# Will this change to a Trainium2 kernel pass its check?

The kernel runs 3 model parts in a row (starcoder3, gmlpb, pe) on the 8 cores of one Trainium2 chip. It is written with Tile and Bass and kept as a source tree under src/, which a build step joins into one file. The check builds it, runs it in the instruction-level simulator with the race detector on, and compares the outputs with a reference. The source before the change passes.

## The change

~~~diff
--- a/src/common/arena.py
+++ b/src/common/arena.py
@@ -1,7 +1,7 @@
 SIZES = {
     "w_q": 9216, "w_kv": 12288, "w_dn": 36864, "x": 6144, "x_own": 3072, "xr": 3840, "mix_own": 768, "bo": 768, "w_up": 36864, "h": 24576, "h4": 6144,
     "mix_": 6144, "h2_": 6144, "w_o": 18432, "q": 3840, "k": 1280, "kv_own": 768, "kv_all": 4096, "kv": 2048, "kv4": 512,
-    "part0": 5120, "recv": 8192, "hid_own": 7680, "res": 7680, "part1": 5120, "x2rows": 6144, "cos_raw": 640, "cos_wide": 1280, "sin_raw": 640, "sin_wide": 1280, "p_cos_raw": 192, "p_cos_wide": 768, "p_sin_raw": 192, "p_sin_wide": 768, "q_raw": 768,
+    "part0": 5120, "recv": 8192, "came": 8192, "part_e": 1024, "hid_own": 7680, "res": 6144, "res4": 1536, "part1": 5120, "x2rows": 6144, "cos_raw": 640, "cos_wide": 1280, "sin_raw": 640, "sin_wide": 1280, "p_cos_raw": 192, "p_cos_wide": 768, "p_sin_raw": 192, "p_sin_wide": 768, "q_raw": 768,
     "g_in0_": 12288, "g_in1_": 12288, "g_out": 12288, "side": 4096, "gx": 1024, "gh": 512, "gate": 3072, "raw": 1024, "gated": 3072, "gt": 1536,
     "g_s": 3072, "b_s": 3072, "b_out": 1024, "b_in": 1024, "xb": 2048, "gy": 2048, "pos_rows": 1024, "pos_turn": 1024, "pos": 512,
     "pos_s": 512, "b_pos": 32, "gst": 32,
@@ -20,18 +20,23 @@
 END = I + 6144
 PLACES = (
     stack(A, "w_q0", "w_q1", "w_kv") | stack(A, "w_dn")
-    | stack(B, "x0", "x1", "x2", "x3", "x_own", "cos_raw", "cos_wide", "sin_raw", "sin_wide") | stack(B, "w_up") | stack(B, "g_in1_0", "g_in1_1", "p_qkv", "p_fold", "hp") | stack(B, "p_dn", "p_h2", "p_recv")
+    | stack(B, "w_up") | stack(B, "came1", "came2", "came3", "p_qkv", "p_fold", "hp") | {"p_part": B + 24576}
     | stack(C, "h", "h4") | stack(C, "h2_0", "h2_1", "h2_2", "h2_3", "h2_4")
-    | stack(C, "g_s0", "b_s0", "b_out0", "b_in0", "gh", "pos_s", "gt") | stack(C + 12288, "gate", "raw0", "raw1", "raw2", "xb", "gy0", "g_s1", "b_s1", "b_out1", "b_in1")
-    | stack(C, "px", "ph_own", "pqk", "pv", "p_mix", "p_xb", "p_xn", "p_h2own", "p_y", "p_ls_a", "p_b_o", "p_ls_m", "p_b_down", "p_hid")
-    | stack(D, "mix_0", "mix_1", "mix_2", "mix_3", "mix_4", "w_o") | stack(D, "g_in0_0", "g_in0_1", "g_out0", "side0", "side1", "side2")
-    | stack(D, "p_o", "p_up") | stack(D, "p_all") | stack(D + 36864, "p_x2", "p_xd")
-    | stack(F, "q", "k", "kv_own", "kv_all", "kv", "kv4") | stack(F, "part0", "recv", "p_m") | stack(G, "xr", "bo")
-    | stack(G, "hid_own") | stack(H, "res") | stack(H, "part1", "gst0", "gst1") | stack(I, "x2rows")
-    | stack(I, "pos_rows0", "pos_rows1", "pos_turn0", "pos_turn1", "b_pos0", "b_pos1", "q_raw") | stack(I, "mix_own0", "mix_own1", "mix_own2", "mix_own3") | stack(G + 4608, "p_cos_raw", "p_cos_wide", "p_sin_raw", "p_sin_wide")
+    | stack(C, "g_s0", "b_s0", "b_out0", "b_in0", "gh", "pos_s", "gt")
+    | stack(C + 12288, "gate", "raw0", "raw1", "raw2", "xb", "gy0", "g_s1", "b_s1", "b_out1", "b_in1")
+    | stack(C, "px", "ph_own", "pqk", "pv", "p_mix", "p_xb", "p_xn", "p_h2own", "p_y", "p_ls_a", "p_b_o", "p_ls_m", "p_hid", "p_h2")
+    | stack(D, "mix_0", "mix_1", "mix_2", "mix_3", "mix_4", "w_o") | stack(D + 30720, "x_own", "cos_raw", "cos_wide", "sin_raw", "sin_wide")
+    | stack(D, "g_in0_0", "g_in0_1", "g_out0", "side0", "side1", "side2") | stack(D, "p_o", "p_up", "p_dn", "p_recv") | stack(D, "p_all")
+    | stack(F, "q", "k", "kv_own", "kv_all", "kv", "kv4") | stack(F, "part0", "recv", "p_m", "gst0", "gst1")
+    | stack(G, "xr", "bo") | stack(G, "hid_own") | stack(G + 4608, "p_cos_raw", "p_cos_wide", "p_sin_raw", "p_sin_wide")
+    | stack(H, "res", "res4") | stack(H, "part1", "part_e") | stack(I, "x2rows")
+    | stack(I, "pos_rows0", "pos_rows1", "pos_turn0", "pos_turn1", "b_pos0", "b_pos1", "q_raw") | stack(I, "mix_own0", "mix_own1", "mix_own2", "mix_own3")
 )
-SAME = {"mix_own4": "kv_own", "x4": "mix_4", "xb2": "p_m", "gated": "gate", "gx": "gt", "gy1": "b_out1", "p_part": "px", "g_out1": "g_out0",
-        "mixg0": "raw0", "mixg1": "raw1", "p_low": "p_xb", "p_raw": "p_xn", "p_t": "p_xn"}
+SAME = {
+    "x0": "mix_0", "x1": "mix_1", "x2": "mix_2", "x3": "mix_3", "x4": "mix_4", "mix_own4": "kv_own", "xb2": "p_m", "gated": "gate", "gx": "gt",
+    "gy1": "b_out1", "mixg0": "raw0", "mixg1": "raw1", "g_in1_0": "g_in0_0", "g_in1_1": "g_in0_1", "g_out1": "g_out0", "came4": "came1",
+    "came5": "came2", "p_low": "p_xb", "p_raw": "p_xn", "p_t": "p_xn", "p_b_down": "p_b_o",
+}
 class Arena:
     def __init__(self, cx, pool):
         self.cx, self.pool = cx, pool
--- a/src/gmlpb/flow.py
+++ b/src/gmlpb/flow.py
@@ -6,11 +6,9 @@
     vec = weights.vectors(cx, arena, b)
     position.bias(cx, sums, vec["b_s"])
     return vec
-def run(cx, arena, work, psum, tail, b, x, vec, pos, w, loads, middle=None):
-    return block(cx, arena, work, psum, b, x, vec, pos, *w, tail, tail.at[f"{c.L}g_a{b}"], tail.at[f"{c.L}b_a{b}"], loads, middle)
-def block(cx, arena, work, psum, b, x, vec, pos, w_in, w_out, table, gain, bias, loads, middle):
-    nc = cx.nc
-    h = expand.enter(cx, arena, work, psum, x, table, gain, bias)
+def block(cx, arena, work, psum, b, x, vec, pos, w, table, loads, middle=None):
+    nc, (w_in, w_out) = cx.nc, w
+    h = expand.enter(cx, arena, work, psum, x, table, table.at[f"{c.L}g_a{b}"], table.at[f"{c.L}b_a{b}"])
     sides = [arena.tile(f"side{n}", [P, c.KEYS, c.WIDE], BF16) for n in range(c.SIDES)]
     raws = [arena.tile(f"raw{n}", [c.TOK, c.WIDE], BF16) for n in range(c.SIDES)]
     stats = arena.tile(f"gst{b}", [P, c.KEYS, 2], F32)
@@ -31,17 +29,18 @@
     nc.gpsimd.tensor_tensor(xb[:], x, vec["b_out"][:], op=ALU.add)
     if middle:
         middle()
-    cx.fill(8)
+    cx.fill(1.6)
     pos_s, means = side.scaled(cx, arena, work, pos, stats[:])
-    center = side.center(cx, work, psum, pos_s, means)
+    center, last = side.center(cx, work, psum, pos_s, means)
+    loads(last)
     gated = arena.tile("gated", [c.TOK, c.HALF], BF16)
     gt = arena.tile("gt", [P, c.HALF // P, c.TOK], BF16)
-    for n in range(c.SIDES):
-        last = side.mix(cx, arena, psum, n, pos_s, sides[n], center, vec["g_s"], vec["b_s"], gated)
-        if n == c.SIDES - 1:
-            loads(last)
-            cx.quiet()
-        contract.turn(cx, psum, gated, gt, n)
+    for n in range(c.SIDES + 1):
+        if n < c.SIDES:
+            side.mix(cx, arena, psum, n, pos_s, sides[n], center, vec["g_s"], vec["b_s"], gated)
+        if n > 0:
+            contract.turn(cx, psum, gated, gt, n - 1)
+    cx.quiet()
     y = arena.tile(f"gy{b}", [c.TOK, c.D], F32 if b == 0 else BF16)
     contract.out(cx, psum, gt, w_out, xb[:], y[:])
     return y[:]
--- a/src/gmlpb/side.py
+++ b/src/gmlpb/side.py
@@ -20,17 +20,16 @@
     return out, means
 def center(cx, work, psum, pos_s, means):
     ps = psum.tile([c.TOK, 2], F32, name="cen_ps", tag="tp")
-    linear.accumulate(cx, ps[:], [(pos_s[:, j, :], means[:, j, :]) for j in range(c.KEYS)])
+    last = linear.accumulate(cx, ps[:], [(pos_s[:, j, :], means[:, j, :]) for j in range(c.KEYS)])
     both = work.tile([c.TOK, 2], F32, name="cen2", tag="cen2")
     cx.nc.vector.tensor_copy(both[:], ps[:])
     out = work.tile([c.TOK, 1], F32, name="cen", tag="cen")
     cx.nc.vector.tensor_tensor(out[:], both[:, 0:1], both[:, 1:2], op=ALU.add)
-    return out
+    return out, last
 def mix(cx, arena, psum, n, pos_s, side, center, gain, bias, out):
     ps = psum.tile([c.TOK, c.WIDE], F32, name="mixg_ps", tag="mm")
-    last = linear.accumulate(cx, ps[:], [(pos_s[:, j, :], side[:, j, :]) for j in range(c.KEYS)])
+    linear.accumulate(cx, ps[:], [(pos_s[:, j, :], side[:, j, :]) for j in range(c.KEYS)])
     t = arena.tile(f"mixg{n % 2}", [c.TOK, c.WIDE], BF16)
     cx.nc.vector.scalar_tensor_tensor(t[:], ps[:], center[:], gain[:, c.block(n)], op0=ALU.subtract, op1=ALU.mult)
     cx.nc.vector.tensor_tensor(out[:, c.block(n)], t[:], bias[:, c.block(n)], op=ALU.add)
-    return last
 
--- a/src/pe/attention.py
+++ b/src/pe/attention.py
@@ -12,11 +12,11 @@
 def project(cx, arena, work, psum, h, w, bias):
     def turned(i):
         ps = psum.tile([P, c.T], F32, name="pqk_ps", tag="mm")
-        last = linear.accumulate(cx, ps[:], [(w[:, k, c.cols(i)], h[:, :, k, :]) for k in range(c.HALF)])
+        linear.accumulate(cx, ps[:], [(w[:, k, c.cols(i)], h[:, :, k, :]) for k in range(c.HALF)])
         raw = arena.tile("p_raw", [P, c.T], BF16, i * 2 * c.T)
         cx.nc.scalar.activation(raw[:], ps[:], ACT.Identity, bias=bias[:, i : i + 1], scale=c.SCALE if i == 0 else 1.0)
-        return raw, last
-    raws, lasts = zip(*[turned(i) for i in range(3)])
+        return raw
+    raws = [turned(i) for i in range(3)]
     out = []
     for i in range(2):
         r = arena.tile("pqk", [P, c.T], BF16, i * 2 * c.T)
@@ -25,7 +25,7 @@
     v = arena.tile("pv", [P, c.TILES, P], BF16)
     ps = flip.flip(cx, psum, [raws[2][:, c.cols(t)] for t in range(c.TILES)])
     evac.copy(cx, v[:], ps[:])
-    return out[0], out[1], v, lasts[-1]
+    return out[0], out[1], v
 class Unit:
     def __init__(self, cx, work, psum, q, k, v, out, head, t):
         self.cx, self.work, self.psum, self.q, self.k, self.v, self.out, self.t = cx, work, psum, q, k, v, out, t
--- a/src/pe/flow.py
+++ b/src/pe/flow.py
@@ -29,30 +29,29 @@
         with phase(cx, "main", [h[:]], 1) as link:
             link.gather(h[:], own[:], "R p k n -> S p R k n")
         cx.quiet()
-        cx.fill(6)
-        q, k, v, last = attention.project(cx, arena, work, psum, h, self.fold, self.bias)
-        weights.rest(cx, arena, last)
+        cx.fill(4.8)
+        q, k, v = attention.project(cx, arena, work, psum, h, self.fold, self.bias)
         send_y()
         own = arena.tile("p_mix", [P, c.T], BF16)
         units = [attention.Unit(cx, work, psum, q, k, v, own, head, t) for head in range(c.HEADS) for t in range(c.TILES)]
         m = arena.tile("p_m", [P, CORES, c.TOK], BF16)
         with phase(cx, "main", [m[:]], 1) as link:
-            stagger.run(cx, units[:3], stagger.ATTENTION, 1.0)
-            cx.quiet()
-            stagger.run(cx, units[3:], stagger.ATTENTION, 1.0)
+            stagger.run(cx, units, stagger.ATTENTION, 0.8)
             link.deal(m[:], own[:], "R p (S n) -> S p R n")
         cx.quiet()
         xb = oproj.residual(cx, arena, y, vec)
-        cx.fill(4)
-        x2 = oproj.out(cx, arena, psum, m, xb, vec["ls_a"])
+        b_down = weights.vector(cx, arena, "b_down")
+        cx.fill(3.2)
+        oproj.out(cx, arena, psum, m, xb, vec["ls_a"])
+        x2 = xb
         h = arena.tile("p_h2", [P, CORES, c.CHUNKS, c.TOK], BF16)
         with phase(cx, "main", [h[:]], 1) as link:
             own = oproj.enter(cx, arena, work, psum, x2, self.table, self.at["g_m"], self.at["b_m"])
             link.gather(h[:], own[:], "R p k n -> S p R k n")
         cx.quiet()
-        xd = mlp.bias(cx, arena, x2, vec)
-        cx.fill(6)
-        self.mlp(h, xd, vec["ls_m"], drain)
+        mlp.bias(cx, x2, b_down, vec["ls_m"])
+        cx.fill(4.8)
+        self.mlp(h, x2, vec["ls_m"], drain)
     def mlp(self, h, xd, ls, drain):
         cx, arena, psum = self.cx, self.arena, self.psum
         hid = arena.tile("p_hid", [P, c.FCHUNKS, c.T], BF16)
--- a/src/pe/mlp.py
+++ b/src/pe/mlp.py
@@ -10,11 +10,9 @@
     seen = lambda f: hid[:, f, :].rearrange("p (t j) -> p j t", j=c.TILES)[:, j, :]
     linear.accumulate(cx, ps[:], [(seen(f), cx.t["p_dn"][:, f, c.block(n)]) for f in range(c.FCHUNKS)])
     evac.copy(cx, out, ps[:])
-def bias(cx, arena, x2, vec):
-    out = arena.tile("p_xd", [c.TOK, c.D], F32)
-    cx.nc.gpsimd.tensor_tensor(out[:], vec["b_down"][:], vec["ls_m"][:], op=ALU.mult)
-    cx.nc.gpsimd.tensor_tensor(out[:], out[:], x2[:], op=ALU.add)
-    return out
+def bias(cx, x2, b_down, ls):
+    cx.nc.gpsimd.tensor_tensor(b_down[:], b_down[:], ls[:], op=ALU.mult)
+    cx.nc.gpsimd.tensor_tensor(x2[:], x2[:], b_down[:], op=ALU.add)
 def total(cx, arena, psum, every, n, ls, xd, out):
     ps = psum.tile([c.TOK, c.WIDE], F32, name="ptot_ps", tag="mm")
     linear.accumulate(cx, ps[:], [(cx.t["eye"][: c.TOK, : c.TOK], every[:, r, c.block(n)]) for r in range(CORES)])
--- a/src/pe/oproj.py
+++ b/src/pe/oproj.py
@@ -8,13 +8,12 @@
         cx.nc.gpsimd.tensor_tensor(xb[:, c.block(n)], xb[:, c.block(n)], y, op=ALU.add)
     return xb
 def out(cx, arena, psum, m, xb, ls):
-    x2 = arena.tile("p_x2", [c.TOK, c.D], F32)
     for n in range(2):
         ps = psum.tile([c.TOK, c.WIDE], F32, name="po_ps", tag="mm")
         linear.accumulate(cx, ps[:], [(m[:, k, :], cx.t["p_o"][:, k, c.block(n)]) for k in range(c.CHUNKS)])
-        cx.nc.vector.tensor_tensor(x2[:, c.block(n)], ps[:], ls[:, c.block(n)], op=ALU.mult)
-        cx.nc.vector.tensor_tensor(x2[:, c.block(n)], x2[:, c.block(n)], xb[:, c.block(n)], op=ALU.add)
-    return x2
+        t = arena.tile("p_t", [c.TOK, c.WIDE], F32)
+        cx.nc.vector.tensor_tensor(t[:], ps[:], ls[:, c.block(n)], op=ALU.mult)
+        cx.nc.vector.tensor_tensor(xb[:, c.block(n)], xb[:, c.block(n)], t[:], op=ALU.add)
 def enter(cx, arena, work, psum, x2, table, gain, bias):
     xn = arena.tile("p_xn", [c.TOK, c.D], BF16)
     norm.whole(cx, work, xn[:], x2[:])
--- a/src/pe/weights.py
+++ b/src/pe/weights.py
@@ -30,9 +30,9 @@
         w = arena.tile(t, [P, k, width], BF16)
         cx.stream.load(w, [(w[:], chunked(cx, n))], after)
 def vectors(cx, arena):
-    out = {}
-    for n in ("ls_a", "b_o", "ls_m", "b_down"):
-        out[n] = arena.tile(f"p_{n}", [c.TOK, c.D], BF16)
-        spread(cx, out[n][:], cx.ins[c.L + n], c.TOK, cx.nc.sync)
+    return {n: vector(cx, arena, n) for n in ("ls_a", "b_o", "ls_m")}
+def vector(cx, arena, n):
+    out = arena.tile(f"p_{n}", [c.TOK, c.D], BF16)
+    spread(cx, out[:], cx.ins[c.L + n], c.TOK, cx.nc.sync)
     return out
 
--- a/src/schedule.py
+++ b/src/schedule.py
@@ -28,7 +28,6 @@
 def stages(cx, arena, keep, work, psum):
     consts.identity(cx, keep)
     star, tail = ColumnTable(cx, keep, psum, "star", STAR), ColumnTable(cx, keep, psum, "tail", TAIL)
-    star.load(cx.nc.gpsimd)
     s = State(cx, arena, keep, work, psum)
     pe = pflow.Flow(cx, arena, keep, work, psum)
     rows, pos, vec, w_in, w_out = {}, {}, {}, {}, {}
@@ -50,18 +49,20 @@
     def next_loads(after):
         w_in[1] = gweights.load_in(cx, arena, 1, after)
         pe.w = pweights.qkv(cx, arena, after)
-        w_out[1] = gweights.load_out(cx, arena, 1)
     def prepare(b):
         vec[b] = gflow.prepare(cx, arena, b, pos[b][1])
-    head.begin(s, lambda: star.flip())
+    head.begin(s, star)
     head.run(s, early_loads, early_flips)
     body.begin(s)
     behind = Behind(s)
     body.run(s, gmlp_loads, lambda: prepare(0))
     behind.pieces()
-    cx.fill(6)
-    x = gflow.run(cx, arena, work, psum, tail, 0, body.edge(s), vec[0], pos[0][0], (w_in[0], w_out[0]), next_loads)
+    cx.fill(3.5)
+    cx.quiet = behind.quiet
+    block = lambda b, x, *hooks: gflow.block(cx, arena, work, psum, b, x, vec[b], pos[b][0], (w_in[b], w_out[b]), tail, *hooks)
+    x = block(0, body.edge(s), next_loads)
+    w_out[1] = gweights.load_out(cx, arena, 1)
     prepare(1)
-    y = gflow.run(cx, arena, work, psum, tail, 1, x, vec[1], pos[1][0], (w_in[1], w_out[1]), lambda after: None, pe.fold_weights)
+    y = block(1, x, lambda after: pweights.rest(cx, arena, after), pe.fold_weights)
     pe.run(y, lambda: behind.send_tail(y), lambda: (behind.drain(), behind.store_tail()))
 
--- a/src/starcoder3/behind.py
+++ b/src/starcoder3/behind.py
@@ -6,23 +6,36 @@
     def __init__(self, s):
         self.s, self.cx = s, s.cx
         dram = lambda name, shape: self.cx.nc.dram_tensor(name, shape, BF16)
-        self.came = [dram(f"came{b}", [c.SHARE if b == 0 else c.ROWS, CORES, c.BLOCK]) for b in range(c.BLOCKS)]
         self.ready = [dram(f"ready{b}", [CORES, c.ROWS, c.BLOCK]) for b in range(c.BLOCKS)]
         self.tail = dram("ready_y1", [CORES, c.MAIN_ROWS, c.BLOCK])
-        outs = [d[:, :, :] for d in [*self.came, *self.ready, self.tail]] + [s.stats[4][:], s.h2[4][:], s.x2rows[c.MAIN_ROWS :]]
+        outs = [d[:, :, :] for d in [*self.ready, self.tail]] + [s.stats[4][:], s.h2[4][:], s.x2rows[c.MAIN_ROWS :]]
         s.far = self.link = standing(self.cx, "far", outs, len(outs))
-        self.parts, self.dealt, self.steps = {}, set(), [[] for _ in range(5)]
+        self.parts, self.came, self.past, self.steps = {}, {}, set(), [[], [], []]
     def pieces(self):
         add, s = self.cx.filler.add, self.s
+        block = lambda b, tiles: [add(1.6, lambda t=t: self.partial(b, t), lambda: b < 3 or b - 2 in self.past) for t in tiles]
+        whole = lambda b: add(0, lambda: self.steps[0].append(b))
+        add(0.3, lambda: body.normalize(s, 4))
+        block(1, range(c.MAIN))
+        add(0.3, lambda: body.flip(s, 4, self.link))
+        block(2, range(c.MAIN))
         for f in range(c.FCHUNKS):
             add(1.6, lambda f=f: body.up(s, 4, [f]))
-        for b in range(c.BLOCKS):
-            for i, t in enumerate([4] if b == 0 else range(c.TILES)):
-                add(1.6, lambda b=b, i=i, t=t: self.partial(b, i, t), lambda b=b: b < 2 or b - 2 in self.dealt)
-            add(0, lambda b=b: self.steps[0].append(b))
-        self.cx.quiet = self.quiet
+        for b in (1, 2, 0):
+            block(b, [4])
+            whole(b)
+        for b in range(3, c.BLOCKS):
+            block(b, range(c.TILES))
+            whole(b)
+    def open(self):
+        names = {0: "recv", 1: "came1", 2: "came2", 3: "came3"}
+        self.came = {b: self.s.arena.tile(n, [c.ROWS, CORES, c.BLOCK], BF16) for b, n in names.items()}
+        self.came |= {4: self.came[1], 5: self.came[2]}
+        self.near = standing(self.cx, "near", [self.came[b][:] for b in range(4)], c.BLOCKS)
     def quiet(self):
-        for i, step in reversed(list(enumerate((self.deal, self.fetch, self.total, self.rest, self.store)))):
+        if self.steps[0] and not self.came:
+            self.open()
+        for i, step in reversed(list(enumerate((self.deal, self.total, self.store)))):
             if self.steps[i]:
                 b = self.steps[i].pop(0)
                 step(b)
@@ -32,29 +45,26 @@
         while self.cx.filler.pieces or any(self.steps):
             self.cx.filler.drain()
             self.quiet()
-    def partial(self, b, i, t):
-        if i == 0:
-            self.parts[b] = self.s.arena.tile(f"part{(b + 1) % 2}", [P, c.TILES, c.BLOCK], BF16)
-        mlp.down(self.cx, self.s.psum, t, b, self.parts[b][:, i, :])
+    def partial(self, b, t):
+        if b not in self.parts:
+            name, tiles = ("part_e", 1) if b == 0 else (f"part{(b + 1) % 2}", c.TILES)
+            self.parts[b] = self.s.arena.tile(name, [P, tiles, c.BLOCK], BF16)
+        mlp.down(self.cx, self.s.psum, t, b, self.parts[b][:, 0 if b == 0 else t, :])
     def deal(self, b):
-        self.dealt.add(b)
+        came = self.came[b]
         if b == 0:
-            self.link.deal(self.came[0][:, :, :], self.parts[0][:, 0, :], "R (S q) n -> S q R n")
+            self.near.deal(came[c.MAIN_ROWS :], self.parts[0][:, 0, :], "R (S q) n -> S q R n")
         else:
-            self.link.deal(self.came[b][:, :, :], self.parts[b][:], "R (S q) t n -> S (t q) R n")
-    def fetch(self, b):
-        self.recv = self.s.arena.tile("recv", [c.ROWS, CORES, c.BLOCK], BF16)
-        self.cx.nc.sync.dma_start(out=self.recv[c.MAIN_ROWS if b == 0 else 0 :], in_=self.came[b][:, :, :])
+            self.near.deal(came[:], self.parts[b][:], "R (S q) t n -> S (t q) R n")
     def total(self, b):
+        self.past.add(b)
         x = self.s.flat[:, b * c.BLOCK : (b + 1) * c.BLOCK]
         if b == 0:
-            mlp.total(self.cx, self.s.psum, self.recv, x, slice(c.MAIN_ROWS, c.ROWS))
+            mlp.total(self.cx, self.s.psum, self.came[0], x, slice(c.MAIN_ROWS, c.ROWS))
         else:
-            mlp.total_on_dve(self.cx, self.recv, x)
+            mlp.total_on_dve(self.cx, self.came[b], x)
         src = self.ready[b]
         self.link.to_first(src[:, :, :], [src[r] for r in range(CORES)], x)
-    def rest(self, b):
-        pass
     def store(self, b):
         self.store_rows(0, self.ready[b], slice(b * c.BLOCK, (b + 1) * c.BLOCK))
     def store_rows(self, i, src, cols):
--- a/src/starcoder3/body.py
+++ b/src/starcoder3/body.py
@@ -44,15 +44,12 @@
     with phase(cx, "main", [s.recv[: c.MAIN_ROWS]], 1) as link:
         prepare()
         up(s, 2)
-        normalize(s, 4)
         for t in (0, 1):
             mlp.down(cx, s.psum, t, 0, part[:, t, :])
-        flip(s, 4, s.far)
         up(s, 3)
         for t in (2, 3):
             mlp.down(cx, s.psum, t, 0, part[:, t, :])
         link.deal(s.recv[: c.MAIN_ROWS], part[:, : c.MAIN, :], "R (S q) t n -> S (t q) R n")
-        cx.quiet()
     s.flat = s.x2rows[:].rearrange("p r n -> p (r n)")
 def edge(s):
     x = s.flat[:, : c.BLOCK]
--- a/src/starcoder3/head.py
+++ b/src/starcoder3/head.py
@@ -5,6 +5,7 @@
 from src.starcoder3 import config as c
 def begin(s, table):
     cx, arena = s.cx, s.arena
+    table.load(cx.nc.scalar)
     s.x = {0: ln_in.load(cx, arena, 0)}
     weights.queries(cx, arena)
     own = ln_in.load_own(cx, arena)
@@ -15,7 +16,7 @@
         s.x[t] = ln_in.load(cx, arena, t)
     alone = ln_in.alone_stats(cx, s.work, s.x[0])
     s.norms[0] = (*ln_in.finish(cx, s.work, alone, 1), 0)
-    s.take_table(*table())
+    s.take_table(*table.flip())
     norm_in(s, 0)
     s.own = own
 def rope_loads(s):
@@ -76,7 +77,7 @@
     every_x = s.keep.tile([P, c.MAIN, 2, 3 * 6], F32, name="every_x")
     every = arena.tile("kv_all", [P, CORES, 2, P], BF16)
     s.mixes = [arena.tile(f"mix_{t}", [P, CORES, c.HEADS, P], BF16) for t in range(c.TILES)]
-    with phase(cx, "main", [every_x[:], every[:]] + [m[:] for m in s.mixes[: c.MAIN]], 3 + c.MAIN, ring=48) as link:
+    with phase(cx, "main", [every_x[:], every[:]], 3, ring=56) as link:
         consts.rest(cx, s.keep)
         wides = rope_loads(s)
         first_queries(s, lambda: ln_in.share(link, every_x, ln_in.own_stats(cx, work, s.own)))
@@ -95,16 +96,18 @@
         fold_keys_values(s)
         oproj.residual(cx, arena)
         weights.out(cx, arena)
+        weights.up(cx, arena)
         all_queries(s, 2)
         flips(s, 3)
         rotate(s, 2)
         own_key_value(s, link, every)
+    with phase(cx, "main", [m[:] for m in s.mixes[: c.MAIN]], c.MAIN) as link:
         s.norms[4] = (*ln_in.finish(cx, work, ln_in.alone_stats(cx, work, s.x[4]), 1), 0)
         norm_in(s, 4)
         all_queries(s, 3)
         late_flips()
         rotate(s, 3)
-        weights.up(cx, arena, qkv.gathered(cx, arena, every))
+        qkv.gathered(cx, arena, every)
         for t in range(c.MAIN):
             qkv.rotate_key(cx, work, s.psum, t)
         last_tile(s)
--- a/src/starcoder3/ln_mid.py
+++ b/src/starcoder3/ln_mid.py
@@ -1,10 +1,11 @@
 from src.common import evac, flip, norm
 from src.common.base import BF16, P
 from src.starcoder3 import config as c
+from src.starcoder3 import oproj
 def normed(cx, work, t, stats):
     mean, rstd = norm.finish(cx, work, stats, P)
     xn = work.tile([P, c.COLS], BF16, name="xm", tag="xm", bufs=1)
-    norm.apply(cx, xn[:], cx.t["res"][:, t, :], mean, rstd)
+    norm.apply(cx, xn[:], oproj.of(cx, t), mean, rstd)
     return xn
 def flips(cx, work, psum, xn, table, gain, bias):
     ps = flip.flip(cx, psum, [xn[:, i * P : (i + 1) * P] for i in range(c.PARTS)])
--- a/src/starcoder3/oproj.py
+++ b/src/starcoder3/oproj.py
@@ -8,9 +8,12 @@
     xr, bo = arena.tile("xr", [P, c.TILES, c.COLS], BF16), arena.tile("bo", [P, c.COLS], BF16)
     cx.stream.load(xr, [(xr[:], cx.ins[c.L + "x"].rearrange("(t p) n -> p t n", p=P)[:, :, bass.ds(cx.rank * c.COLS, c.COLS)])])
     spread(cx, bo[:], cx.ins[c.L + "b_o"], P)
-    res = arena.tile("res", [P, c.TILES, c.COLS], F32)
+    arena.tile("res", [P, c.MAIN, c.COLS], F32)
+    arena.tile("res4", [P, c.COLS], F32)
     for t in range(c.TILES):
-        nc.gpsimd.tensor_tensor(res[:, t, :], xr[:, t, :], bo[:], op=ALU.add)
+        nc.gpsimd.tensor_tensor(of(cx, t), xr[:, t, :], bo[:], op=ALU.add)
+def of(cx, t):
+    return cx.t["res4"][:] if t == c.MAIN else cx.t["res"][:, t, :]
 def half(cx, psum, ps, m, i):
     ps = psum.tile([P, c.COLS], F32, name="o_ps", tag="mm") if i == 0 else ps
     w, n = cx.t["w_o"], CORES // 2
@@ -18,11 +21,11 @@
     linear.accumulate(cx, ps[:], pairs, start=i == 0, stop=i == 1)
     return ps
 def close(cx, ps, t, stats):
-    res = cx.t["res"][:, t, :]
+    res = of(cx, t)
     cx.nc.vector.tensor_tensor(res, ps[:], res, op=ALU.add)
     norm.chunk_stats(cx, stats, res)
 def row_share(cx, arena, t, b_down):
     xb = arena.tile("xb2", [P, c.COLS], BF16)
-    cx.nc.gpsimd.tensor_tensor(xb[:], cx.t["res"][:, t, :], b_down[:], op=ALU.add)
+    cx.nc.gpsimd.tensor_tensor(xb[:], of(cx, t), b_down[:], op=ALU.add)
     return xb
 
--- a/src/starcoder3/qkv.py
+++ b/src/starcoder3/qkv.py
@@ -29,7 +29,7 @@
 def gathered(cx, arena, every):
     kv = arena.tile("kv", [P, c.GROUP, 2, P], BF16)
     at = (cx.rank_on(cx.nc.vector) // c.GROUP) * c.GROUP
-    return cx.nc.vector.tensor_copy(kv[:], every[:, bass.ds(at, c.GROUP), :, :])
+    cx.nc.vector.tensor_copy(kv[:], every[:, bass.ds(at, c.GROUP), :, :])
 def rotate_key(cx, work, psum, t):
     raw = cx.t["kv4"][:, 0, :] if t == c.MAIN else cx.t["kv"][:, t, 0, :]
     rope.rotate(cx, work, psum, cx.t["k"][:, t, :], raw, cx.t["half_swap"], cx.t["cos"][:, c.cols(t)], cx.t["sin"][:, c.cols(t)])
--- a/src/starcoder3/weights.py
+++ b/src/starcoder3/weights.py
@@ -17,8 +17,8 @@
     cx.stream.load(w, [(w[:, :, : c.HD], chunked(cx, "w_k")), (w[:, :, c.HD :], chunked(cx, "w_v"))])
 def out(cx, arena):
     load(cx, arena, "w_o", [P, c.CHUNKS, c.COLS], "w_o", 2)
-def up(cx, arena, after):
-    load(cx, arena, "w_up", [P, c.CHUNKS, c.FCHUNKS * P], "w_up", 4, after)
+def up(cx, arena):
+    load(cx, arena, "w_up", [P, c.CHUNKS, c.FCHUNKS * P], "w_up", 4)
 def down(cx, arena, after=None):
     load(cx, arena, "w_dn", [P, c.FCHUNKS, c.D], "w_down", 3, after)
 
~~~

## Review

The diff moves many tiles in the arena and moves the deal links. What does src/common/arena.py hold before the change, in particular the bases A to I and stack?

~~~text
$ cat -n src/common/arena.py | sed -n '1,80p'
1	SIZES = {
2	    "w_q": 9216, "w_kv": 12288, "w_dn": 36864, "x": 6144, "x_own": 3072, "xr": 3840, "mix_own": 768, "bo": 768, "w_up": 36864, "h": 24576, "h4": 6144,
3	    "mix_": 6144, "h2_": 6144, "w_o": 18432, "q": 3840, "k": 1280, "kv_own": 768, "kv_all": 4096, "kv": 2048, "kv4": 512,
4	    "part0": 5120, "recv": 8192, "hid_own": 7680, "res": 7680, "part1": 5120, "x2rows": 6144, "cos_raw": 640, "cos_wide": 1280, "sin_raw": 640, "sin_wide": 1280, "p_cos_raw": 192, "p_cos_wide": 768, "p_sin_raw": 192, "p_sin_wide": 768, "q_raw": 768,
5	    "g_in0_": 12288, "g_in1_": 12288, "g_out": 12288, "side": 4096, "gx": 1024, "gh": 512, "gate": 3072, "raw": 1024, "gated": 3072, "gt": 1536,
6	    "g_s": 3072, "b_s": 3072, "b_out": 1024, "b_in": 1024, "xb": 2048, "gy": 2048, "pos_rows": 1024, "pos_turn": 1024, "pos": 512,
7	    "pos_s": 512, "b_pos": 32, "gst": 32,
8	    "p_qkv": 6144, "p_fold": 3072, "p_o": 16384, "p_up": 8192, "p_dn": 8192, "hp": 3072, "p_m": 768, "p_h2": 6144, "p_recv": 16384,
9	    "px": 1024, "ph_own": 384, "pqk": 1536, "pv": 768, "p_mix": 768, "p_xb": 4096, "p_x2": 4096, "p_xn": 2304, "p_h2own": 768,
10	    "p_hid": 3072, "p_part": 6144, "p_xd": 4096, "p_y": 2048, "p_all": 16384, "p_ls_a": 2048, "p_b_o": 2048, "p_ls_m": 2048, "p_b_down": 2048,
11	}
12	def size(name):
13	    return SIZES[name] if name in SIZES else SIZES[name.rstrip("0123456789")]
14	def stack(at, *names):
15	    out = {}
16	    for n in names:
17	        out[n], at = at, at + -(-size(n) // 32) * 32
18	    return out
19	A, B, C, D, F, G, H, I = 0, 36864, 73728, 104448, 153600, 167936, 175616, 183296
20	END = I + 6144
21	PLACES = (
22	    stack(A, "w_q0", "w_q1", "w_kv") | stack(A, "w_dn")
23	    | stack(B, "x0", "x1", "x2", "x3", "x_own", "cos_raw", "cos_wide", "sin_raw", "sin_wide") | stack(B, "w_up") | stack(B, "g_in1_0", "g_in1_1", "p_qkv", "p_fold", "hp") | stack(B, "p_dn", "p_h2", "p_recv")
24	    | stack(C, "h", "h4") | stack(C, "h2_0", "h2_1", "h2_2", "h2_3", "h2_4")
25	    | stack(C, "g_s0", "b_s0", "b_out0", "b_in0", "gh", "pos_s", "gt") | stack(C + 12288, "gate", "raw0", "raw1", "raw2", "xb", "gy0", "g_s1", "b_s1", "b_out1", "b_in1")
26	    | stack(C, "px", "ph_own", "pqk", "pv", "p_mix", "p_xb", "p_xn", "p_h2own", "p_y", "p_ls_a", "p_b_o", "p_ls_m", "p_b_down", "p_hid")
27	    | stack(D, "mix_0", "mix_1", "mix_2", "mix_3", "mix_4", "w_o") | stack(D, "g_in0_0", "g_in0_1", "g_out0", "side0", "side1", "side2")
28	    | stack(D, "p_o", "p_up") | stack(D, "p_all") | stack(D + 36864, "p_x2", "p_xd")
29	    | stack(F, "q", "k", "kv_own", "kv_all", "kv", "kv4") | stack(F, "part0", "recv", "p_m") | stack(G, "xr", "bo")
30	    | stack(G, "hid_own") | stack(H, "res") | stack(H, "part1", "gst0", "gst1") | stack(I, "x2rows")
31	    | stack(I, "pos_rows0", "pos_rows1", "pos_turn0", "pos_turn1", "b_pos0", "b_pos1", "q_raw") | stack(I, "mix_own0", "mix_own1", "mix_own2", "mix_own3") | stack(G + 4608, "p_cos_raw", "p_cos_wide", "p_sin_raw", "p_sin_wide")
32	)
33	SAME = {"mix_own4": "kv_own", "x4": "mix_4", "xb2": "p_m", "gated": "gate", "gx": "gt", "gy1": "b_out1", "p_part": "px", "g_out1": "g_out0",
34	        "mixg0": "raw0", "mixg1": "raw1", "p_low": "p_xb", "p_raw": "p_xn", "p_t": "p_xn"}
35	class Arena:
36	    def __init__(self, cx, pool):
37	        self.cx, self.pool = cx, pool
38	    def tile(self, name, shape, dtype, sub=0):
39	        t = self.pool.tile(shape, dtype, name=name, offset=PLACES[SAME.get(name, name)] + sub)
40	        self.cx.t[name] = t
41	        return t
~~~

arena.py lines 19-41 showed fixed byte offsets (A 0, B 36864, C 73728, D 104448, F 153600, G 167936, H 175616, I 183296) and that tile() passes the offset to pool.tile, without an explicit wait of its own. In what order does src/schedule.py open pools, load weights and call the phases?

~~~text
$ cat -n src/schedule.py | sed -n '1,80p'
1	from src.common import consts
2	from src.common.arena import Arena
3	from src.common.base import Ctx
4	from src.common.vectors import ColumnTable
5	from src.gmlpb import config as gc
6	from src.gmlpb import flow as gflow
7	from src.gmlpb import weights as gweights
8	from src.pe import config as pc
9	from src.gmlpb import position
10	from src.pe import flow as pflow
11	from src.pe import weights as pweights
12	from src.starcoder3 import config as sc
13	from src.starcoder3 import body, head
14	from src.starcoder3.behind import Behind
15	from src.starcoder3.state import State
16	def run(tc, ins, outs):
17	    cx = Ctx(tc, ins, outs)
18	    with tc.tile_pool(name="arena", bufs=1) as ap, tc.tile_pool(name="keep", bufs=1) as keep, tc.tile_pool(name="work", bufs=2) as work, tc.psum_pool(name="psum", bufs=2) as psum:
19	        with tc.manual_schedule():
20	            stages(cx, Arena(cx, ap), keep, work, Psum(psum))
21	class Psum:
22	    def __init__(self, pool):
23	        self.pool = pool
24	    def tile(self, shape, dtype, name, tag):
25	        return self.pool.tile(shape, dtype, name=name, tag=tag, bufs=5 if tag == "mm" else 3)
26	STAR = [sc.L + n for n in ("b_a", "g_a", "b_q", "b_k", "b_v", "g_m", "b_m", "b_up")]
27	TAIL = [gc.L + n + str(b) for b in range(gc.BLOCKS) for n in ("g_a", "b_a")] + [pc.L + n for n in ("g_a", "b_a", "b_q", "b_k", "b_v", "g_m", "b_m", "b_up")]
28	def stages(cx, arena, keep, work, psum):
29	    consts.identity(cx, keep)
30	    star, tail = ColumnTable(cx, keep, psum, "star", STAR), ColumnTable(cx, keep, psum, "tail", TAIL)
31	    star.load(cx.nc.gpsimd)
32	    s = State(cx, arena, keep, work, psum)
33	    pe = pflow.Flow(cx, arena, keep, work, psum)
34	    rows, pos, vec, w_in, w_out = {}, {}, {}, {}, {}
35	    def early_loads():
36	        tail.load(cx.nc.gpsimd)
37	        consts.row_picks(cx, keep, gc.FF // gc.WIDE, gc.TOK)
38	        for b in range(gc.BLOCKS):
39	            rows[b] = position.load(cx, arena, b)
40	        for b in range(gc.BLOCKS):
41	            rows[b] = (*rows[b], position.turned(cx, arena, rows[b][0], b))
42	        pe.table_loads()
43	    def early_flips():
44	        pe.take_table(*tail.flip())
45	        for b in range(gc.BLOCKS):
46	            pos[b] = position.flipped(cx, keep, psum, *rows[b], b)
47	        pe.tables()
48	    def gmlp_loads():
49	        w_in[0], w_out[0] = gweights.load_in(cx, arena, 0), gweights.load_out(cx, arena, 0)
50	    def next_loads(after):
51	        w_in[1] = gweights.load_in(cx, arena, 1, after)
52	        pe.w = pweights.qkv(cx, arena, after)
53	        w_out[1] = gweights.load_out(cx, arena, 1)
54	    def prepare(b):
55	        vec[b] = gflow.prepare(cx, arena, b, pos[b][1])
56	    head.begin(s, lambda: star.flip())
57	    head.run(s, early_loads, early_flips)
58	    body.begin(s)
59	    behind = Behind(s)
60	    body.run(s, gmlp_loads, lambda: prepare(0))
61	    behind.pieces()
62	    cx.fill(6)
63	    x = gflow.run(cx, arena, work, psum, tail, 0, body.edge(s), vec[0], pos[0][0], (w_in[0], w_out[0]), next_loads)
64	    prepare(1)
65	    y = gflow.run(cx, arena, work, psum, tail, 1, x, vec[1], pos[1][0], (w_in[1], w_out[1]), lambda after: None, pe.fold_weights)
66	    pe.run(y, lambda: behind.send_tail(y), lambda: (behind.drain(), behind.store_tail()))
~~~

schedule.py line 19 runs all stages under manual_schedule. Which file of src/common defines the filler?

~~~text
$ grep -rnE 'def |^class |ring=' src/common
src/common/flip.py:2:def flip(cx, psum, blocks, name="flip"):
src/common/norm.py:7:def chunk_stats(cx, out, v):
src/common/norm.py:11:def rsqrt(cx, pool, out, v):
src/common/norm.py:24:def rsqrt_on_act(cx, pool, out, v):
src/common/norm.py:28:def finish(cx, pool, stats, rows):
src/common/norm.py:34:def apply(cx, out, v, mean, rstd):
src/common/norm.py:36:def whole(cx, pool, out, v):
src/common/base.py:13:class Ctx:
src/common/base.py:14:    def __init__(self, tc, ins, outs):
src/common/base.py:21:    def rank_on(self, engine):
src/common/arena.py:12:def size(name):
src/common/arena.py:14:def stack(at, *names):
src/common/arena.py:35:class Arena:
src/common/arena.py:36:    def __init__(self, cx, pool):
src/common/arena.py:38:    def tile(self, name, shape, dtype, sub=0):
src/common/stream.py:3:class Stream:
src/common/stream.py:4:    def __init__(self, cx):
src/common/stream.py:7:    def load(self, tile, pairs, after=None):
src/common/stream.py:16:def cut(tile, src, pieces):
src/common/evac.py:2:def copy(cx, out, ps):
src/common/evac.py:8:def affine(cx, out, ps, gain, bias):
src/common/evac.py:14:def shift(cx, out, ps, bias):
src/common/consts.py:4:def fill_where(nc, out, pattern, compare, fill, base=0, rows=1):
src/common/consts.py:6:def identity(cx, pool):
src/common/consts.py:13:def row_picks(cx, pool, k, n):
src/common/consts.py:18:def window_masks(cx, pool):
src/common/consts.py:26:def half_swap(cx, pool):
src/common/consts.py:32:def pair_swap(cx, pool):
src/common/consts.py:39:def rest(cx, pool):
src/common/rope.py:2:def rotate(cx, work, psum, out, q, swap, cos, sin):
src/common/rope.py:13:def load(cx, arena, name, src, tiles, copies, queue):
src/common/rope.py:21:def table(cx, psum, wide, tiles, store):
src/common/vectors.py:2:class ColumnTable:
src/common/vectors.py:3:    def __init__(self, cx, pool, psum, name, names):
src/common/vectors.py:9:    def load(self, queue):
src/common/vectors.py:13:    def flip(self):
src/common/vectors.py:18:    def col(self, i):
src/common/vectors.py:20:def spread(cx, out, src, rows, queue=None):
src/common/fill.py:1:class Filler:
src/common/fill.py:2:    def __init__(self):
(55 lines in all)
~~~

Filler is at line 1 of src/common/fill.py. What does fill do with the amount, and what happens when a piece's guard is false?

~~~text
$ cat -n src/common/fill.py | sed -n '1,50p'
1	class Filler:
2	    def __init__(self):
3	        self.pieces = []
4	    def add(self, cost, fn, may=lambda: True):
5	        self.pieces.append((cost, fn, may))
6	    def fill(self, us):
7	        while self.pieces and us > 0 and self.pieces[0][2]():
8	            cost, fn, _ = self.pieces.pop(0)
9	            fn()
10	            us -= cost
11	    def drain(self):
12	        self.fill(float("inf"))
~~~

fill.py line 7 stops at a false guard and fills in order. First hazards: p_qkv (B+24576) and came tiles may be written before the filler has run the up(4) pieces that read w_up; x tiles share mix places; w_o now lies over x_own and the cos and sin raws; the stand-alone near link's barrier. Where in src is every filler, fill and quiet use?

~~~text
$ grep -rnE 'fill\(|filler|quiet' src
src/starcoder3/body.py:20:        cx.filler.drain()
src/starcoder3/body.py:24:            cx.filler.drain()
src/starcoder3/body.py:29:        cx.filler.drain()
src/starcoder3/body.py:55:        cx.quiet()
src/starcoder3/body.py:70:    cx.filler.add(2.4, first)
src/starcoder3/body.py:71:    cx.filler.add(2.4, second)
src/starcoder3/behind.py:16:        add, s = self.cx.filler.add, self.s
src/starcoder3/behind.py:23:        self.cx.quiet = self.quiet
src/starcoder3/behind.py:24:    def quiet(self):
src/starcoder3/behind.py:32:        while self.cx.filler.pieces or any(self.steps):
src/starcoder3/behind.py:33:            self.cx.filler.drain()
src/starcoder3/behind.py:34:            self.quiet()
src/starcoder3/head.py:112:        cx.filler.drain()
src/starcoder3/head.py:115:    add, own = cx.filler.add, s.arena.tile("kv4", [P, 2, P], BF16)
src/pe/flow.py:31:        cx.quiet()
src/pe/flow.py:32:        cx.fill(6)
src/pe/flow.py:41:            cx.quiet()
src/pe/flow.py:44:        cx.quiet()
src/pe/flow.py:46:        cx.fill(4)
src/pe/flow.py:52:        cx.quiet()
src/pe/flow.py:54:        cx.fill(6)
src/pe/attention.py:7:    cx.fill(3)
src/pe/oproj.py:21:    cx.fill(3)
src/schedule.py:62:    cx.fill(6)
src/common/base.py:18:        self.t, self.turn, self.filler = {}, 0, Filler()
src/common/base.py:19:        self.fill, self.quiet = self.filler.fill, lambda: None
src/common/fill.py:6:    def fill(self, us):
src/common/fill.py:12:        self.fill(float("inf"))
src/common/stagger.py:8:        cx.fill(idle)
src/gmlpb/expand.py:7:    cx.fill(3)
src/gmlpb/flow.py:23:    cx.quiet()
src/gmlpb/flow.py:34:    cx.fill(8)
src/gmlpb/flow.py:43:            cx.quiet()
~~~

The release of a tile at an explicit offset is decided in the library. Where do the docs treat an overlap at an offset, the release of tiles and manual_schedule?

~~~text
$ grep -rnE 'offset: |offset=|overlap|manual_schedule|def release|released' docs
(library or docs, not printed)
~~~

The grep pointed to docs/trainium-docs/programming-models/02-tile.md lines 48-69 for hand-placed tiles; gmlpb/flow.py fills 8 once per block and calls middle before it; expand.py line 7 fills 3. What exactly does a first write wait for?

~~~text
$ cat -n docs/trainium-docs/programming-models/02-tile.md | sed -n '44,104p'
(library or docs, not printed)
~~~

02-tile.md lines 46-65 showed that a first write waits for the last use of tiles written earlier on its bytes. pe/weights.py defines qkv, rest and vectors, of which the change moves qkv and rest in time. Which tiles and stream loads do they make, in what order?

~~~text
$ cat -n src/pe/weights.py | sed -n '1,50p'
1	from src.common import linear
2	from src.common.base import ALU, BF16, F32, P
3	from src.common.vectors import spread
4	from src.pe import config as c
5	def chunked(cx, name):
6	    return cx.ins[c.L + name].rearrange("(k p) n -> p k n", p=P)
7	def qkv(cx, arena, after=None):
8	    w = arena.tile("p_qkv", [P, c.CHUNKS, 3 * P], BF16)
9	    cx.stream.load(w, [(w[:, :, c.cols(i)], chunked(cx, n)) for i, n in enumerate(("w_q", "w_k", "w_v"))], after)
10	    return w
11	def folded(cx, arena, work, psum, w, table, at):
12	    nc = cx.nc
13	    out = arena.tile("p_fold", [P, c.HALF, 3 * P], BF16)
14	    gain, b_a = at["g_a"], at["b_a"]
15	    ba = work.tile([P, c.CHUNKS], BF16, name="p_ba", tag="p_ba")
16	    nc.vector.tensor_copy(ba[:], table.cols[:, b_a : b_a + c.CHUNKS])
17	    bias = work.tile([P, 3], F32, name="p_bias", tag="p_bias")
18	    for i, n in enumerate(("b_q", "b_k", "b_v")):
19	        ps = psum.tile([P, 1], F32, name="pb_ps", tag="tp")
20	        linear.accumulate(cx, ps[:], [(w[:, k, c.cols(i)], ba[:, k : k + 1]) for k in range(c.CHUNKS)])
21	        nc.vector.tensor_tensor(bias[:, i : i + 1], ps[:], table.col(at[n]), op=ALU.add)
22	    nc.vector.tensor_scalar(bias[:, 0:1], bias[:, 0:1], c.SCALE, None, op0=ALU.mult)
23	    for k in range(c.HALF):
24	        low = arena.tile("p_low", [P, 3 * P], F32, k % 2 * 12 * P)
25	        nc.vector.tensor_scalar(low[:], w[:, k, :], table.col(gain + k), None, op0=ALU.mult)
26	        nc.vector.scalar_tensor_tensor(out[:, k, :], w[:, k + c.HALF, :], table.col(gain + k + c.HALF), low[:], op0=ALU.mult, op1=ALU.add)
27	    return out, bias
28	def rest(cx, arena, after=None):
29	    for n, t, k, width in (("w_o", "p_o", c.CHUNKS, c.D), ("w_up", "p_up", c.CHUNKS, c.FCHUNKS * P), ("w_down", "p_dn", c.FCHUNKS, c.D)):
30	        w = arena.tile(t, [P, k, width], BF16)
31	        cx.stream.load(w, [(w[:], chunked(cx, n))], after)
32	def vectors(cx, arena):
33	    out = {}
34	    for n in ("ls_a", "b_o", "ls_m", "b_down"):
35	        out[n] = arena.tile(f"p_{n}", [c.TOK, c.D], BF16)
36	        spread(cx, out[n][:], cx.ins[c.L + n], c.TOK, cx.nc.sync)
37	    return out
~~~

Block and tile numbers were not shown yet. What are the values of FCHUNKS, BLOCKS, TILES, SHARE, MAIN_ROWS, ROWS in the starcoder3 config?

~~~text
$ grep -rnE = src/starcoder3/config.py
2:L = "starcoder3_"
3:T, D, FF = 640, 3072, 6144
4:HD = 128
5:TILES, MAIN = T // P, 4
6:CHUNKS = D // P
7:WINDOW = 3
8:HEADS = D // HD // CORES
9:GROUP = 4
10:SCALE = 0.088388348
11:COLS = D // CORES
12:PARTS = COLS // P
13:FCHUNKS = FF // CORES // P
14:BLOCK = 512
15:BLOCKS = D // BLOCK
16:SHARE = P // CORES
17:ROWS, MAIN_ROWS = TILES * SHARE, MAIN * SHARE
~~~

The config lines 3-17 give FCHUNKS as 6144 / 8 / 128 = 6, BLOCKS as 3072 / 512 = 6 and MAIN 4. Pieces reach only partial(2, 2) before pe.fold_weights reads p_qkv if expand fills once per block, so the six up(4) pieces come after. Does src/gmlpb/expand.py fill in enter or in each block?

~~~text
$ cat -n src/gmlpb/expand.py | sed -n '1,40p'
1	from src.common import evac, flip, linear, norm
2	from src.common.base import ACT, BF16, F32, P
3	from src.gmlpb import config as c
4	def enter(cx, arena, work, psum, x, table, gain, bias):
5	    xn = arena.tile("gx", [c.TOK, c.D], BF16)
6	    norm.whole(cx, work, xn[:], x)
7	    cx.fill(3)
8	    ps = flip.flip(cx, psum, [xn[:, k * P : (k + 1) * P] for k in range(c.CHUNKS)])
9	    h = arena.tile("gh", [P, c.CHUNKS, c.TOK], BF16)
10	    for k in range(c.CHUNKS):
11	        evac.affine(cx, h[:, k, :], ps[:, k, :], table.col(gain + k), table.col(bias + k))
12	    return h
13	def block(cx, psum, h, w_in, b_in, n, out):
14	    ps = psum.tile([c.TOK, c.WIDE], F32, name="in_ps", tag="mm")
15	    w = w_in[n // c.SIDES * c.HALF]
16	    pairs = [(cx.t["picks"][:, n, :], b_in[:])] + [(h[:, k, :], w[:, k, c.block(n % c.SIDES)]) for k in range(c.CHUNKS)]
17	    linear.accumulate(cx, ps[:], pairs)
18	    cx.nc.scalar.activation(out, ps[:], ACT.Gelu_apprx_tanh, scale=1.0)
~~~

expand.py line 7 is inside enter, so it fills once per block. body.py line 49 calls mlp.down before the up of tile 4 has run. Which part of hid_own does mlp.down read for tile t, and what does mlp.up read?

~~~text
$ cat -n src/starcoder3/mlp.py | sed -n '1,50p'
1	from src.common import evac, linear
2	from src.common.base import ACT, ALU, BF16, CORES, F32, P
3	from src.starcoder3 import config as c
4	def up(cx, psum, t, h, f, bias):
5	    ps = psum.tile([P, P], F32, name="up_ps", tag="mm")
6	    w = cx.t["w_up"]
7	    last = linear.accumulate(cx, ps[:], [(w[:, r * c.PARTS + i, c.cols(f)], h[:, r, i, :]) for r in range(CORES) for i in range(c.PARTS)])
8	    cx.nc.scalar.activation(cx.t["hid_own"][:, f, c.cols(t)], ps[:], ACT.Gelu_apprx_tanh, bias=bias, scale=1.0)
9	    return last
10	def down(cx, psum, t, b, out):
11	    ps = psum.tile([P, c.BLOCK], F32, name="dn_ps", tag="mm")
12	    block = slice(b * c.BLOCK, (b + 1) * c.BLOCK)
13	    linear.accumulate(cx, ps[:], [(cx.t["hid_own"][:, f, c.cols(t)], cx.t["w_dn"][:, f, block]) for f in range(c.FCHUNKS)])
14	    evac.copy(cx, out, ps[:])
15	def total(cx, psum, every, x2, rows):
16	    top = rows.stop
17	    ps = psum.tile([top, c.BLOCK], F32, name="tot_ps", tag="mm")
18	    linear.accumulate(cx, ps[:], [(cx.t["eye"][rows, :top], every[rows, r, :]) for r in range(CORES)])
19	    cx.nc.vector.tensor_tensor(x2[rows], ps[rows], x2[rows], op=ALU.add)
20	def total_on_dve(cx, every, x2):
21	    add = lambda o, a, b: cx.nc.vector.tensor_tensor(o, a, b, op=ALU.add)
22	    add(every[:, 0:4, :], every[:, 0:4, :], every[:, 4:8, :])
23	    add(every[:, 0:2, :], every[:, 0:2, :], every[:, 2:4, :])
24	    add(every[:, 0, :], every[:, 0, :], every[:, 1, :])
25	    add(x2, every[:, 0, :], x2)
~~~

mlp.py line 7 reads all 24 chunks of w_up in every up piece. The fold in block 1 therefore precedes the six up(4) pieces on the PE. What does Tile say when the order makes a wait depend on a later use: a refusal or a stale read?

~~~text
$ grep -rnE 'manual_schedule|Deadlock detected|last use|used later' docs/trainium-docs/programming-models
(library or docs, not printed)
~~~

Line 184 of 02-tile.md showed that in a manual_schedule region without engines= every engine issues in the written order. Line 206 showed that in such a region the compile stops with a deadlock if the pool slot for one instruction is freed only by a later one on the same engine. The slot of p_qkv over w_up seems to close such a cycle through the load: the load needs the slot, the fold in block 1 needs the load, and the fold stands before up(4) on its engine. Does the check stop at this cycle?

## Verdict

1. The change leaves p_qkv at B+24576, now behind three came tiles of 8192 instead of two g_in1 tiles of 12288. w_up fills B to B+36864, so they overlap. Behind.pieces now puts the six up(4) pieces after the main tiles of blocks 1 and 2, and fills shrink.
2. Before, up(4) came first: fill(6) ran four pieces and expand.enter's fill(3) two, so w_up was finished before next_loads.
3. Now fill(3.5) runs normalize and partial(1, 0), (1, 1). Block 0's enter runs (1, 2), (1, 3); fill(1.6) runs flip and (2, 0). Block 1's enter runs (2, 1), (2, 2). The filler grep shows no other fill before middle, and quiet has no step yet.
4. mlp.down before the up of tile 4: for tile t, mlp.py line 13 reads only the columns of t in hid_own, so these partials of tiles 0 to 3 do not read what up(4) writes.
5. Block 0's next_loads writes p_qkv; its first write waits for the last use of w_up (02-tile.md line 48). mlp.py line 7 reads all 24 chunks of w_up in each up(4) piece, still unissued.
6. Block 1 calls fold_weights as middle, before its fill(1.6). pe/weights.py line 20 reads p_qkv in matmuls, written ahead of up(4) on the same engine. schedule.py line 19 keeps written order; 02-tile.md line 206 says that a slot which only a later instruction of the same engine frees stops the compile as a deadlock; here the cycle likely closes through the load, which waits for the slot while the fold waits for the load. This risk weighs most, and it likely fires.
7. Open: the near link's barrier, the split head phase, x tiles on mix places, w_o over x_own and rope raws, g_in1 on g_in0, gst in F, in-place x2 in pe, ring 56. Each is weighed below the cycle of step 6, which was worked out on read lines.

Forecast: deadlock.

## The check

~~~text
tile_stack_starcoder3_gmlpb_pe.py: 42 modules, 1402 lines
E   concourse.bass_interp.DeadlockException: Deadlock detected!
E   Tile p_qkv_2917 (needed by I-6210, InstRemoteWaitInc from src/common/stream.py:10) is waiting for a slot of tag 'offset=61440 bytes=6144 bufs=1 align_bytes=32' of pool 'arena' (bufs=1); live tiles on the bytes of that tag's free slots: w_up_829.
E   Tile b_in1_2988 (needed by I-2989, InstDMACopy from src/gmlpb/weights.py:18) is waiting for a slot of tag 'offset=103424 bytes=1024 bufs=1 align_bytes=32' of pool 'arena' (bufs=1); live tiles on the bytes of that tag's free slots: h2_4_1637.
E   If tiles on the same bytes must be live at the same time, give one of them other bytes, for example with offset= or a larger ring window.
Core 0 deadlocked waiting for tile slot p_qkv_2917 (space=SB, bytes=786432, tag=Some("offset=61440 bytes=6144 bufs=1 align_bytes=32_arena_97")) in I-6210
Core 0 deadlocked waiting for tile slot b_in1_2988 (space=SB, bytes=131072, tag=Some("offset=103424 bytes=1024 bufs=1 align_bytes=32_arena_97")) in I-2989
(cores stuck: [0]; every core's waits and its program are in check.log)
1 failed
~~~

## Finding the cause

The check stopped at p_qkv waiting for w_up and also at b_in1 (offset 103424) waiting for h2_4, both last read by the up(4) pieces. From which queues are the vectors of block 1 loaded in src/gmlpb/weights.py?

~~~text
$ cat -n src/gmlpb/weights.py | sed -n '1,40p'
1	from src.common.base import BF16, P
2	from src.common.vectors import spread
3	from src.gmlpb import config as c
4	def load_in(cx, arena, b, after=None):
5	    src = cx.ins[f"{c.L}w_in{b}"].rearrange("(k p) n -> p k n", p=P)
6	    out = {}
7	    for i, h in enumerate((c.HALF, 0)):
8	        out[h] = arena.tile(f"g_in{b}_{i}", [P, c.CHUNKS, c.HALF], BF16)
9	        cx.stream.load(out[h], [(out[h][:], src[:, :, h : h + c.HALF])], after)
10	    return out
11	def load_out(cx, arena, b, after=None):
12	    w = arena.tile(f"g_out{b}", [P, c.HALF // P, c.D], BF16)
13	    cx.stream.load(w, [(w[:], cx.ins[f"{c.L}w_out{b}"].rearrange("(k p) n -> p k n", p=P))], after)
14	    return w
15	def vectors(cx, arena, b):
16	    name = lambda n: cx.ins[f"{c.L}{n}{b}"]
17	    b_in = arena.tile(f"b_in{b}", [c.FF // c.WIDE, c.WIDE], BF16)
18	    cx.nc.gpsimd.dma_start(out=b_in[:], in_=name("b_in").rearrange("(k n) -> k n", n=c.WIDE))
19	    out = {"b_in": b_in}
20	    for n, width in (("g_s", c.HALF), ("b_s", c.HALF), ("b_out", c.D)):
21	        out[n] = arena.tile(f"{n}{b}", [c.TOK, width], BF16)
22	        spread(cx, out[n][:], name(n), c.TOK, cx.nc.gpsimd)
23	    return out
~~~

gmlpb/flow.py line 7 calls position.bias in prepare, after the vector loads. On which engine does position.bias work?

~~~text
$ grep -rnE 'nc\.|^def ' src/gmlpb/position.py
4:def load(cx, arena, b):
8:        mine, at = slice(t * c.SHARE, (t + 1) * c.SHARE), bass.ds(cx.rank_on(cx.nc.gpsimd) * c.SHARE + t * P, c.SHARE)
9:        cx.nc.gpsimd.dma_start(out=rows[mine], in_=cx.ins[f"{c.L}w_pos{b}"][at, :])
10:        cx.nc.gpsimd.dma_start(out=b_pos[mine], in_=cx.ins[f"{c.L}b_pos{b}"][at, :], allow_slow_non_contiguous=True)
12:def turned(cx, arena, rows, b):
16:        cx.nc.gpsimd.tensor_copy(turn[:, j, :].rearrange("x (r t h) -> x r t h", t=c.TILES, h=c.SHARE // c.KEYS), seen)
18:def flipped(cx, keep, psum, rows, b_pos, turn, b):
21:        cx.nc.tensor.transpose(ps[:, j, :], turn[:, j, :], cx.t["eye"][: c.TOK, : c.TOK])
23:    cx.nc.vector.tensor_copy(pos[:], ps[:])
25:    cx.nc.vector.tensor_reduce(out=sums[:, 0:1], in_=rows[:], axis=AXIS.X, op=ALU.add)
26:    cx.nc.vector.tensor_copy(sums[:, 1:2], b_pos[:])
28:def bias(cx, sums, b_s):
29:    cx.nc.vector.tensor_scalar(b_s[:], b_s[:], sums[:, 0:1], sums[:, 1:2], op0=ALU.mult, op1=ALU.add)
~~~

position.bias runs before expand.enter of block 1. Which engines does norm.whole use?

~~~text
$ cat -n src/common/norm.py | sed -n '1,45p'
1	from src.common.base import ACT, ALU, F32, I32
2	EPS = 1e-5
3	STATS = 6
4	WIDEST = 512
5	GUESS = float(0x5F3759DF)
6	STEPS = 3
7	def chunk_stats(cx, out, v):
8	    n = v.shape[-1]
9	    for i in range(0, n, WIDEST):
10	        cx.nc.vector.bn_stats(out=out[:, i // WIDEST, :], in_=v[:, i : i + WIDEST] if n > WIDEST else v)
11	def rsqrt(cx, pool, out, v):
12	    nc, shape = cx.nc.vector, list(v.shape)
13	    x, half, u = (pool.tile(shape, F32, name=f"rs_{i}", tag=f"rs_{i}") for i in range(3))
14	    nc.tensor_scalar(x[:], v, EPS, None, op0=ALU.add)
15	    nc.tensor_scalar(half[:], v, EPS, -0.5, op0=ALU.add, op1=ALU.mult)
16	    nc.tensor_scalar(out.bitcast(I32), x[:].bitcast(I32), -0.5, GUESS, op0=ALU.mult, op1=ALU.add)
17	    for _ in range(STEPS):
18	        if shape[1] == 1:
19	            nc.scalar_tensor_tensor(u[:], out, half[:], out, op0=ALU.mult, op1=ALU.mult)
20	        else:
21	            nc.tensor_tensor(u[:], out, out, op=ALU.mult)
22	            nc.tensor_tensor(u[:], u[:], half[:], op=ALU.mult)
23	        nc.scalar_tensor_tensor(out, u[:], 1.5, out, op0=ALU.add, op1=ALU.mult)
24	def rsqrt_on_act(cx, pool, out, v):
25	    root = pool.tile(list(v.shape), F32, name="root", tag="root")
26	    cx.nc.scalar.activation(root[:], v, ACT.Sqrt, bias=cx.t["eps"][: v.shape[0]], scale=1.0)
27	    cx.nc.vector.reciprocal(out, root[:])
28	def finish(cx, pool, stats, rows):
29	    mv = pool.tile([rows, 2], F32, name="mv", tag="mv")
30	    cx.nc.vector.bn_aggr(out=mv[:], in_=stats)
31	    rstd = pool.tile([rows, 1], F32, name="rstd", tag="rstd")
32	    rsqrt(cx, pool, rstd[:], mv[:, 1:2])
33	    return mv[:, 0:1], rstd[:]
34	def apply(cx, out, v, mean, rstd):
35	    cx.nc.vector.tensor_scalar(out, v, mean, rstd, op0=ALU.subtract, op1=ALU.mult)
36	def whole(cx, pool, out, v):
37	    rows, n = v.shape
38	    stats = pool.tile([rows, -(-n // WIDEST), STATS], F32, name="stats", tag="stats")
39	    chunk_stats(cx, stats, v)
40	    mean, rstd = finish(cx, pool, stats[:], rows)
41	    apply(cx, out, v, mean, rstd)
~~~

The message names two waits only. Which instructions and lines does check.log list as stuck?

~~~text
$ grep -rnE 'deadlocked|waiting|stuck|blocked|pending' check.log
4:Core 0, ins I-6211, InstNoOp from src/common/stream.py:10 deadlocked waiting for instruction I-6210, InstRemoteWaitInc from src/common/stream.py:10 to start in instruction I-6211
5:Core 0, ins I-2919, BassTileCriticalSection from src/common/stream.py:10 deadlocked waiting for instruction I-6210, InstRemoteWaitInc from src/common/stream.py:10 to start in instruction I-2919
6:Core 0, ins I-2919, BassTileCriticalSection from src/common/stream.py:10 deadlocked waiting for instruction I-6211, InstNoOp from src/common/stream.py:10 to start in instruction I-2919
7:Core 0, ins I-2923, InstRemoteWaitInc from src/common/stream.py:10 deadlocked waiting for instruction I-6210, InstRemoteWaitInc from src/common/stream.py:10 to complete in instruction I-2923
8:Core 0, ins I-2923, InstRemoteWaitInc from src/common/stream.py:10 deadlocked waiting for instruction I-2919, BassTileCriticalSection from src/common/stream.py:10 to start in instruction I-2923
9:Core 0, ins I-6212, InstNoOp from src/common/stream.py:10 deadlocked waiting for instruction I-2919, BassTileCriticalSection from src/common/stream.py:10 to start in instruction I-6212
10:Core 0, ins I-6212, InstNoOp from src/common/stream.py:10 deadlocked waiting for instruction I-2923, InstRemoteWaitInc from src/common/stream.py:10 to start in instruction I-6212
11:Core 0, ins I-6213, InstRemoteWaitInc from src/common/stream.py:10 deadlocked waiting for instruction I-2923, InstRemoteWaitInc from src/common/stream.py:10 to complete in instruction I-6213
12:Core 0, ins I-6213, InstRemoteWaitInc from src/common/stream.py:10 deadlocked waiting for instruction I-6212, InstNoOp from src/common/stream.py:10 to start in instruction I-6213
13:Core 0, ins I-6215, InstRemoteWaitInc from src/common/stream.py:10 deadlocked waiting for instruction I-6213, InstRemoteWaitInc from src/common/stream.py:10 to start in instruction I-6215
14:Core 0, ins I-6216, InstNoOp from src/common/stream.py:10 deadlocked waiting for instruction I-6212, InstNoOp from src/common/stream.py:10 to start in instruction I-6216
15:Core 0, ins I-6216, InstNoOp from src/common/stream.py:10 deadlocked waiting for instruction I-6215, InstRemoteWaitInc from src/common/stream.py:10 to start in instruction I-6216
16:Core 0, ins I-2985, BassTileCriticalSection from src/common/stream.py:10 deadlocked waiting for instruction I-6215, InstRemoteWaitInc from src/common/stream.py:10 to start in instruction I-2985
17:Core 0, ins I-2985, BassTileCriticalSection from src/common/stream.py:10 deadlocked waiting for instruction I-6216, InstNoOp from src/common/stream.py:10 to start in instruction I-2985
18:Core 0, ins I-2987, InstRemoteWaitInc from src/common/stream.py:10 deadlocked waiting for instruction I-6215, InstRemoteWaitInc from src/common/stream.py:10 to complete in instruction I-2987
[cut]
~~~

Up pieces evacuate by nc.scalar (mlp.py line 8). Does an order with all six ups before block 1's flip and fold pass the build and the run?

The scheduler names p_qkv (offset 61440) waiting for w_up, and b_in1 (offset 103424) waiting for h2_4. Both old tiles have their last readers in the six up(4) pieces. Behind.pieces now queues these after block(2, range(c.MAIN)), and gmlpb/flow.py fills 1.6 instead of 8. Fills of 3.5, 3, 1.6 and 3 end at partial(2, 2). Block 1's expand.block, which reads b_in1, and fold_weights, which reads p_qkv, are then written ahead of the ups on the same engine, and manual_schedule keeps that order. The moved block(2) line and the cut fill in block set it off. With the ups directly after flip and a fill of 6.4, block 0 runs flip and four ups (0.3 + 4 * 1.6 = 6.7, the last starting with 1.3 left), and block 1's fill of 3 runs the other two.

~~~diff
--- a/src/gmlpb/flow.py
+++ b/src/gmlpb/flow.py
@@ -29,7 +29,7 @@
     nc.gpsimd.tensor_tensor(xb[:], x, vec["b_out"][:], op=ALU.add)
     if middle:
         middle()
-    cx.fill(1.6)
+    cx.fill(6.4)
     pos_s, means = side.scaled(cx, arena, work, pos, stats[:])
     center, last = side.center(cx, work, psum, pos_s, means)
     loads(last)
--- a/src/starcoder3/behind.py
+++ b/src/starcoder3/behind.py
@@ -18,9 +18,9 @@
         add(0.3, lambda: body.normalize(s, 4))
         block(1, range(c.MAIN))
         add(0.3, lambda: body.flip(s, 4, self.link))
-        block(2, range(c.MAIN))
         for f in range(c.FCHUNKS):
             add(1.6, lambda f=f: body.up(s, 4, [f]))
+        block(2, range(c.MAIN))
         for b in (1, 2, 0):
             block(b, [4])
             whole(b)
~~~

The build likely orders both tiles, since the ups stand before the first reader of b_in1 and p_qkv, and the check likely passes. The near link over came tiles and the split head phase were not worked through, so a later failure there remains possible.

~~~text
tile_stack_starcoder3_gmlpb_pe.py: 42 modules, 1402 lines
Relative error of output 0 in the simulator: 4.945e-03
Relative error of output 1 in the simulator: 7.250e-03
Relative error of output 2 in the simulator: 7.747e-03
1 passed
~~~

The fix was run again with one part left out at a time (lines of the changed kernel):
- src/gmlpb/flow.py:32: needed; without it: E   concourse.bass_interp.DeadlockException: Deadlock detected!
- src/starcoder3/behind.py:21: needed; without it: E   concourse.bass_interp.DeadlockException: Deadlock detected!
- src/starcoder3/behind.py:24: needed; without it: E   concourse.bass_interp.WorkerFailure: Worker process crashed during simulation: 1 (exit code 1), 3 (exit code 1), 4 (exit code 1), 6 (exit code 1), 7 (exit code 1), 8 (exit code 1)

## Why

The changed kernel stops at the build: Tile's scheduler names p_qkv waiting for bytes on which w_up is live, and b_in1 for bytes of h2_4. Behind.pieces in src/starcoder3/behind.py queues the six up(4) pieces, the last readers of both old tiles, behind block 2's main tiles, and src/gmlpb/flow.py fills 1.6 instead of 8. Block 1's expand.block (reading b_in1) and fold_weights (reading p_qkv) are thus written before the ups. These readers need loads that wait for the ups. Queuing the ups before block 2 and filling 6.4 passed; with the fill edit left out, the deadlock returned. The runs do not separate the two waits.

In these runs, the build failed when up(4) pieces were still written behind block 1's readers of p_qkv and b_in1, and held when all six came first.

Read before the verdict: src/common/arena.py:1-80, src/schedule.py:1-80, src/common/fill.py:1-50, docs/trainium-docs/programming-models/02-tile.md:44-104, src/pe/weights.py:1-50, src/gmlpb/expand.py:1-40, src/starcoder3/mlp.py:1-50.
